# Will this change to a Trainium2 kernel pass its check?

The kernel runs 3 model parts in a row (jina, sd15, granite350) on the 8 cores of one Trainium2 chip. It is written with Tile and Bass and kept as a source tree under src/, which a build step joins into one file. The check builds it, runs it in the instruction-level simulator with the race detector on, and compares the outputs with a reference. The source before the change passes.

## The change

~~~diff
--- a/src/common/consts.py
+++ b/src/common/consts.py
@@ -10,17 +10,26 @@
     c.eye, c.ones = r.place("eye", [128, 128]), r.place("ones", [128, 128])
     c.ramp = r.place("ramp", [128, 128], F32)
     c.sign = r.place("sign", [128, 1], F32)
+    c.sign_row, c.own_row = r.place("sign_row", [1, 1], F32), r.place("own_row", [1, 4])
     c.eps = {e: r.place(f"eps{e}", [128, 1], F32) for e in (1e-05, 1e-06)}
     c.raw = [r.place(f"vec_raw{i}", [128, 128]) for i in range(2)]
     c.vec = [r.place(f"vec{i}", [128, 128], F32) for i in range(2)]
     return c
 def load_own(k):
-    sign = k.nc.inline_tensor(np.repeat(np.array([[1.0], [-1.0]], np.float32), 128, axis=1), name="sign_table")
-    slope = k.ins["jina_slope"][:].partition_broadcast(128)
+    c = k.const
+    sign = k.nc.inline_tensor(np.array([[1.0], [-1.0]], np.float32), name="sign_table")
     k.stream.load("load_own", [
-        (k.const.sign, k.const.sign[:], sign[bass.ds(k.parity, 1), :].rearrange("a p -> p a")),
-        (k.jina.slope_b, k.jina.slope_b[:], slope),
+        (c.sign_row, c.sign_row[:], sign[bass.ds(k.parity, 1), :]), (c.own_row, c.own_row[:, 0:3], k.ins["jina_slope"][:].unsqueeze(0)),
     ])
+def spread_own(k, bank):
+    c, slope = k.const, k.jina.slope
+    with Section(k, "own", c.sign_row, c.own_row, c.ones, c.sign, slope, bank) as s:
+        d = s.dve(k.dve.tensor_copy(out=c.own_row[:, 3:4], in_=c.sign_row[:]))
+        k.pe.wait_ge(s.DVE, d)
+        n = s.pe(k.pe.matmul(bank[:, 0:4], lhsT=c.ones[0:1, :], rhs=c.own_row[:], start=True, stop=True))
+        k.dve.wait_ge(s.PE, n)
+        s.dve(k.dve.tensor_scalar(out=slope[:], in0=bank[:, 0:3], scalar1=-1.0, scalar2=None, op0=ALU.mult))
+        s.dve(k.dve.tensor_copy(out=c.sign[:], in_=bank[:, 3:4]))
 def make(k):
     c = k.const
     with Section(k, "consts", *c.eps.values()) as s:
--- a/src/granite/load.py
+++ b/src/granite/load.py
@@ -8,8 +8,8 @@
     return w, w[:], k.ins[f"granite350_w_{name}"][:, :].rearrange(TILED, p=128)
 def past_keys(k, half, after):
     k.stream.load("g_load_keys", _past(k, "k", k.granite.past)[2 * half : 2 * half + 2], after=after)
-def past_values(k, after):
-    k.stream.load("g_load_values", _past(k, "v", k.granite.values), after=after)
+def past_values(k, first, last, after):
+    k.stream.load("g_load_values", _past(k, "v", k.granite.values)[first:last], after=after)
 def weights(k, names, after):
     t = k.granite
     tensors = {"q": t.wq, "k": t.wk, "v": t.wv, "o": t.wo, "gate": t.w_gate, "up": t.w_up, "down": t.w_down}
--- a/src/jina/attend.py
+++ b/src/jina/attend.py
@@ -12,9 +12,7 @@
         s.act(k.act.activation(out=t.gap[:, 1, :], in_=t.gap[:, 1, :], func=ACT.Abs, bias=k.const.sign[:]))
 def biases(k):
     t = k.jina
-    with Section(k, "j_bias", t.gap, t.slope, t.slope_b, *t.bias) as s:
-        d = s.dve(k.dve.tensor_scalar(out=t.slope[:], in0=t.slope_b[:], scalar1=-1.0, scalar2=None, op0=ALU.mult))
-        k.dve.wait_ge(s.DVE, d)
+    with Section(k, "j_bias", t.gap, t.slope, *t.bias) as s:
         for c in range(3):
             s.dve(k.dve.tensor_scalar(out=t.bias[c][:], in0=t.gap[:], scalar1=t.slope[:, c : c + 1], scalar2=None, op0=ALU.mult))
 def window(slot):
@@ -25,15 +23,17 @@
         for i, slot in enumerate(p.part.slots) for c in range(3)
     ]
 def scores(k, u, bank):
-    t, b = k.jina, u.b
+    t = k.jina
     rows = slice(64, 128) if u.c == 1 else slice(0, 64)
     q, key = (t.q_c, t.k_c) if u.c == 2 else (t.q_ab, t.k_ab)
-    both = lambda ap: ap.rearrange("p (a j) -> p a j", a=2)
-    with Section(k, "j_scores", q, key, t.bias[u.c], t.s[b], t.low[b]) as s:
+    with Section(k, "j_scores", q, key, bank) as s:
         for lo, hi in ((0, 512), (512, 768)):
             last = k.pe.matmul(bank[:, lo:hi], lhsT=q[rows, 128 * u.slot : 128 * u.slot + 128], rhs=key[rows, lo:hi], start=True, stop=True)
-        n = s.pe(last)
-        k.dve.wait_ge(s.PE, n)
+        s.pe(last)
+def weigh(k, u, bank):
+    t, b = k.jina, u.b
+    both = lambda ap: ap.rearrange("p (a j) -> p a j", a=2)
+    with Section(k, "j_weigh", t.bias[u.c], t.s[b], t.low[b]) as s:
         d = s.dve(k.dve.tensor_tensor_reduce(
             out=both(t.s[b][:]), in0=both(bank[:, 0:768]), in1=t.bias[u.c][:, :, window(u.slot)],
             scale=-1.0, scalar=3.0e38, op0=ALU.add, op1=ALU.min, accum_out=t.low[b][:],
@@ -42,14 +42,16 @@
         k.act.wait_ge(s.DVE, d)
         a = s.act(k.act.activation(out=t.p[b][:], in_=t.s[b][:], func=ACT.Exp, bias=t.low[b][:], scale=-1.0, accum_out=t.sum[b][:]))
         s.out(s.ACT, a, t.p[b], t.sum[b])
+def invert(k, u):
+    t, b, diag = k.jina, u.b, k.jina.diag[u.d]
+    with Section(k, "j_invert", t.sum[b], t.inv[b], diag, k.const.eye) as s:
+        d = s.dve(k.dve.reciprocal(out=t.inv[b][:], in_=t.sum[b][:]))
+        k.dve.wait_ge(s.DVE, d)
+        s.dve(k.dve.tensor_scalar(out=diag[:], in0=k.const.eye[:], scalar1=t.inv[b][:], scalar2=None, op0=ALU.mult))
 def turn(k, u):
     t, b, b4, b5, pt, diag = k.jina, u.b, k.ps.b4, k.ps.b5, k.jina.pt[u.d], k.jina.diag[u.d]
-    with Section(k, "j_turn", pt, t.sum[b], t.inv[b], k.const.eye) as s:
+    with Section(k, "j_turn", pt) as s:
         at = lambda j: slice(128 * j, 128 * j + 128)
-        d = s.dve(k.dve.reciprocal(out=t.inv[b][:], in_=t.sum[b][:]))
-        k.dve.wait_ge(s.DVE, d)
-        d = s.dve(k.dve.tensor_scalar(out=diag[:], in0=k.const.eye[:], scalar1=t.inv[b][:], scalar2=None, op0=ALU.mult))
-        k.pe.wait_ge(s.DVE, d)
         for j in range(4):
             last = mm.turn(k, b4[:, at(j)], t.p[b][:, at(j)], diag[:])
         n = s.pe(last)
--- a/src/jina/load.py
+++ b/src/jina/load.py
@@ -9,7 +9,10 @@
     x = k.ins["jina_x"][:, :].rearrange("(s p two) f -> two s p f", two=2, p=128)
     mine, other = (x[bass.ds(at, 1)][0] for at in (k.parity, k.sp.snap(1 - k.parity)))
     slots = [(t.x[i], t.x[i][:], (mine if i < 3 else other)[i % 3]) for i in range(6)]
-    k.stream.load("j_load_x", [*slots, _weight(k, t.wq, "q"), _weight(k, t.wv, "v")])
+    k.stream.load("j_load_x", slots)
+def others(k):
+    t = k.jina
+    k.stream.load("j_load_wqv", [_weight(k, t.wq, "q"), _weight(k, t.wv, "v")])
 def own(k):
     t, ins = k.jina, k.ins
     loads, at = [], 0
--- a/src/jina/plan.py
+++ b/src/jina/plan.py
@@ -26,7 +26,6 @@
     third = r.place("j_s2", [128, D], F32), r.place("j_p2", [128, D])
     r.used = after
     t.slope = r.place("j_slope", [128, 3], F32)
-    t.slope_b = r.place("j_slope_b", [128, 3])
     t.bias = [r.place(f"j_bias{c}", [128, 2, 640], F32) for c in range(3)]
     t.k_ab, t.k_c = r.place("j_k_ab", [128, D]), r.place("j_k_c", [64, D])
     t.q_ab, t.q_c = r.place("j_q_ab", [128, 384]), r.place("j_q_c", [64, 384])
--- a/src/jina/qkv.py
+++ b/src/jina/qkv.py
@@ -6,6 +6,10 @@
     t = k.jina
     with Section(k, "j_turn_x", *t.x, t.x_t, k.const.eye, k.ps.P0, k.ps.P1) as s:
         _turn(k, s)
+def keys(k):
+    t = k.jina
+    with Section(k, "j_keys", t.x_t, t.wk, k.ps.P0) as s:
+        s.pe(_features(k, k.ps.P0, t.wk, 0, 128, 768))
 def project(k):
     t, ps = k.jina, k.ps
     used = (t.x_t, t.wq, t.wk, t.wv, t.k_ab, t.k_c, t.q_ab, t.q_c, t.v, k.const.vec[0], ps.P0, ps.P1, ps.b4, ps.b5, ps.b6, ps.b7)
@@ -32,8 +36,6 @@
 def _project(k, s):
     t, ps = k.jina, k.ps
     col = lambda name, i, rows: vectors.column(k, name, i, rows)
-    n = s.pe(_features(k, ps.P0, t.wk, 0, 128, 768))
-    k.dve.wait_ge(s.PE, n)
     s.dve(k.dve.tensor_scalar(out=t.k_ab[:], in0=ps.P0[:, 0:768], scalar1=col("jina_b_k", 0, 128), scalar2=None, op0=ALU.add))
     n = s.pe(_features(k, ps.b4, t.wq, 0, 128, 384))
     k.dve.wait_ge(s.PE, n)
--- a/src/schedule.py
+++ b/src/schedule.py
@@ -41,7 +41,7 @@
     warm(k, pair, 3, 512)
 def _begin(k):
     name = lambda layer: [n for n, _ in layer]
-    t = k.jina
+    t, ps = k.jina, k.ps
     j_load.keys(k)
     consts.make(k)
     k.dve.memset(k.sd15.wcq[:, :, 640:688], 0.0)
@@ -52,128 +52,133 @@
     k.parity = k.sp.snap(k.pid & 1)
     j_load.positions(k)
     consts.load_own(k)
+    j_load.others(k)
     vectors.load(k, name(jina.VECTORS)[:3], "act")
     ffn.table(k, ffn.LOGS)
-    warm(k, k.ps.b7, 10)
+    warm(k, ps.b7, 10)
     vectors.load(k, name(jina.VECTORS)[3:], "sp")
+    j_qkv.turn(k)
+    j_qkv.keys(k)
+    consts.spread_own(k, ps.b6)
     j_attend.gaps(k)
-    j_qkv.turn(k)
-    vectors.make(k, 0, k.ps.b7)
+    vectors.make(k, 0, ps.b7)
     vectors.load(k, name(sd15.VECTORS + granite.VECTORS), "act")
     j_load.own(k)
     s_load.memory(k)
     s_load.own(k, None)
     s_load.cross(k, None)
     g_keys.shift_table(k)
+    j_qkv.project(k)
     j_attend.biases(k)
-    j_qkv.project(k)
     g_load.past_keys(k, 0, None)
-    g_load.past_keys(k, 1, None)
 def _jina(k):
     t, ps = k.jina, k.ps
     crit, rest = t.crit, t.rest
-    a, b, c = j_attend.scores, j_attend.turn, j_attend.mix
+    s, x, r, b, c = (lambda i, *bank, f=f: f(k, u[i], *bank) for f in (j_attend.scores, j_attend.weigh, j_attend.invert, j_attend.turn, j_attend.mix))
     u = j_attend.units(crit, 0) + j_attend.units(rest, 3)
-    a(k, u[0], ps.P0), a(k, u[1], ps.P1), warm(k, ps.b6, 3), a(k, u[2], ps.P0), warm(k, ps.b6, 2)
-    b(k, u[0]), warm(k, ps.b6, 1), c(k, u[0]), b(k, u[1]), warm(k, ps.b6, 1), c(k, u[1]), b(k, u[2]), warm(k, ps.b6, 1), c(k, u[2])
+    s(0, ps.P0), s(1, ps.P1), x(0, ps.P0), x(1, ps.P1), s(2, ps.P0), r(0), r(1), b(0), x(2, ps.P0)
+    c(0), b(1), r(2), c(1), b(2), c(2)
     exchange.scatter(k, crit.mix_in[:], crit.mix[:])
     j_mixer.own_rows(k)
-    s_memory.make(k)
-    a(k, u[3], ps.P0), warm(k, ps.P1, 4, 512)
+    s(3, ps.P0), x(3, ps.P0), warm(k, ps.P1, 4, 512)
     j_mixer.project(k, crit)
     _norm(k, j_mixer.job(k, crit, "a"), ps.P1)
     exchange.gather(k, crit.all[:], crit.x1_b[:].rearrange(FLAT))
-    exchange.gather(k, k.sd15.cross[:], k.sd15.pack[:], "side")
     ffn.table(k, ffn.TANH)
     j_mixer.add_bias(k, crit)
-    a(k, u[4], ps.P0), a(k, u[5], ps.P1), b(k, u[3]), c(k, u[3]), b(k, u[4]), c(k, u[4]), a(k, u[6], ps.P0)
+    r(3), b(3), s(4, ps.P0), x(4, ps.P0), c(3), s(5, ps.P1), x(5, ps.P1), s(6, ps.P0), x(6, ps.P0)
     s_load.feed(k, crit.all)
+    g_load.past_keys(k, 1, None)
     banks = (ps.P1[:, 0:512], 0), (ps.P1[:, 512:1024], 1), (ps.b6[:], 2)
     ffn.whole(k, j_mixer.net(k, crit), (ps.P1, ps.b6), banks)
     ffn.table(k, ffn.LOGS)
     exchange.scatter(k, crit.sums[:], crit.all[:])
-    b(k, u[5]), a(k, u[7], ps.P0), c(k, u[5]), b(k, u[6]), c(k, u[6])
+    r(4), r(5), b(4), c(4), b(5), r(6), c(5), b(6), c(6)
     vectors.make(k, 1, ps.b4)
     j_mixer.total(k, crit)
     _norm(k, j_mixer.job(k, crit, "m"), ps.P1)
 def _sd15(k):
     t, ps, rest, crit = k.sd15, k.ps, k.jina.rest, k.jina.crit
     every, sums = t.all[:, :, 0:160], t.sums[:, :, 0:160]
-    a, b, c, u = j_attend.scores, j_attend.turn, j_attend.mix, j_attend.units(rest, 3)
+    u = j_attend.units(rest, 3)[4:]
+    s, x, r, b, c = (lambda i, *bank, f=f: f(k, u[i - 7], *bank) for f in (j_attend.scores, j_attend.weigh, j_attend.invert, j_attend.turn, j_attend.mix))
     net = j_mixer.net(k, rest)
     _norm(k, s_own.first_job(k, crit.y_t), ps.P1)
     exchange.gather(k, every, t.h[:].rearrange(FLAT))
-    b(k, u[4]), c(k, u[4]), a(k, u[5], ps.P0)
+    s(7, ps.P0), x(7, ps.P0), s(8, ps.P0), x(8, ps.P0), r(7), b(7), c(7)
     s_own.residual(k, crit.y_t)
-    rows_out.turn(k, crit.y_t, crit.y, 6, 32, ps.P0)
-    rows_out.send(k, "j_crit", crit.y, 32, 768, k.outs[0][0:256, :])
     s_own.scores(k)
-    b(k, u[5]), c(k, u[5])
+    g_load.weights(k, "q", t.qk)
+    r(8), b(8), c(8)
     exchange.scatter(k, rest.mix_in[:], rest.mix[:], "side")
-    g_load.weights(k, "qkv", t.qk)
     s_own.values(k)
     exchange.scatter(k, sums, every)
+    s_memory.make(k)
+    exchange.gather(k, k.sd15.cross[:], k.sd15.pack[:], "side")
+    rows_out.turn(k, crit.y_t, crit.y, 6, 32, ps.P0)
     j_mixer.project(k, rest)
-    norm.layer(k, j_mixer.job(k, rest, "a"))
-    exchange.gather(k, rest.all[:], rest.x1_b[:].rearrange(FLAT), "side")
-    g_load.weights(k, "o", t.sums)
+    g_load.weights(k, "kvo", t.sums)
     s_cross.total(k)
     _norm(k, s_cross.job(k, "c"), ps.P1)
-    ffn.table(k, ffn.TANH)
+    norm.center(k, j_mixer.job(k, rest, "a"))
     s_cross.add_bias(k, "sd15_b_co")
     s_cross.scores(k)
-    ffn.part_gate(k, net, 0)
+    norm.finish(k, j_mixer.job(k, rest, "a"))
+    exchange.gather(k, rest.all[:], rest.x1_b[:].rearrange(FLAT), "side")
     s_cross.values(k)
-    ffn.part_up(k, net, 0)
-    ffn.table(k, ffn.LOGS)
     s_cross.project(k)
     g_keys.rotation(k)
     _norm(k, s_cross.job(k, "m"), ps.P1)
     exchange.gather(k, every, t.h[:].rearrange(FLAT))
+    rows_out.send(k, "j_crit", crit.y, 32, 768, k.outs[0][0:256, :])
     ffn.table(k, ffn.TANH)
     s_cross.add_bias(k, "sd15_b_down")
     j_mixer.add_bias(k, rest)
-    ffn.part_gate(k, net, 1), ffn.part_up(k, net, 1)
-    g_load.past_values(k, t.all)
+    ffn.part_gate(k, net, 0), ffn.part_up(k, net, 0)
+    g_load.past_values(k, 0, 3, t.all)
     ffn.whole(k, s_feed.net(k), (ps.P1, ps.b6, ps.b7), ((ps.b7[:], 0), (ps.P1[:, 0:512], 0), (ps.P1[:, 512:1024], 1)))
     exchange.scatter(k, sums, every)
-    ffn.part_gate(k, net, 2), ffn.part_up(k, net, 2)
-    ffn.table(k, ffn.LOGS)
-    g_keys.turn(k, 0)
+    ffn.part_gate(k, net, 1), ffn.part_up(k, net, 1)
+    g_load.past_values(k, 3, 4, t.sums)
+    g_load.weights(k, ("gate", "up", "down"), None)
     s_feed.total(k)
 def _granite(k):
     t, ps, rest, crit = k.granite, k.ps, k.jina.rest, k.jina.crit
     every, sums = t.all[:, :, 0:128], t.sums[:, :, 0:128]
     net = j_mixer.net(k, rest)
     g_project.start(k, k.sd15.y_t)
+    ffn.table(k, ffn.LOGS)
     norm.rms(k, g_project.job(k, "a"))
-    g_keys.turn(k, 1), g_keys.turn(k, 2)
-    g_load.weights(k, ("gate", "up", "down"), k.sd15.y_t)
-    rows_out.turn(k, k.sd15.y_t, k.sd15.y, 5, 32, ps.P0)
-    rows_out.send(k, "s", k.sd15.y, 32, 640, k.outs[1][:, :])
+    for i in range(3):
+        g_keys.turn(k, i)
     g_project.project(k)
     for i in range(3, 8):
         g_keys.turn(k, i)
+    ffn.table(k, ffn.TANH)
     g_attend.scores(k)
-    warm(k, ps.P0, 4)
+    ffn.part_gate(k, net, 2)
     g_attend.weights(k)
-    warm(k, ps.P0, 2)
+    ffn.part_up(k, net, 2)
     g_attend.values(k)
-    for m in range(6):
-        ffn.part_down(k, net, m)
-    exchange.scatter(k, rest.sums[:], rest.all[:], "side")
+    rows_out.turn(k, k.sd15.y_t, k.sd15.y, 5, 32, ps.P0)
+    rows_out.send(k, "s", k.sd15.y, 32, 640, k.outs[1][:, :])
+    ffn.table(k, ffn.LOGS)
     g_feed.out_project(k)
     norm.rms(k, g_project.job(k, "m"))
     exchange.gather(k, every, t.h[:].rearrange(FLAT))
     ffn.table(k, ffn.TANH)
+    for m in range(6):
+        ffn.part_down(k, net, m)
     ffn.whole(k, g_feed.net(k), (ps.P1, ps.b6, ps.b7), ((ps.b6[:], 0), (ps.b7[:], 0)))
     exchange.scatter(k, sums, every)
+    exchange.scatter(k, rest.sums[:], rest.all[:], "side")
     ffn.table(k, ffn.LOGS)
+    warm(k, ps.P1, 5)
+    g_feed.total(k)
+    rows_out.turn(k, t.y_t, t.y, 8, 16, ps.P1)
+    rows_out.send(k, "g", t.y, 16, 1024, k.outs[2][:, :], parity=False, stream=None)
     j_mixer.total(k, rest)
     norm.layer(k, j_mixer.job(k, rest, "m"))
     rows_out.turn(k, rest.y_t, rest.y, 6, 64, ps.P0)
-    g_feed.total(k)
-    rows_out.turn(k, t.y_t, t.y, 8, 16, ps.P0)
-    rows_out.send(k, "g", t.y, 16, 1024, k.outs[2][:, :], parity=False, stream=None)
     rows_out.send(k, "j_rest", rest.y, 64, 768, k.outs[0][256:768, :])
 
~~~

## Review

The diff moves loads, splits score and turn sections, replaces a broadcast load with a matmul, and reorders four functions of src/schedule.py (_begin, _jina, _sd15, _granite). The first question is which files make up src and how the tree is laid out.

~~~text
$ wc -l src/*
    1 src/NAME
  206 src/build.py
   50 src/common/arena.py
   37 src/common/consts.py
   11 src/common/ctx.py
   12 src/common/exchange.py
  101 src/common/ffn.py
    7 src/common/mm.py
   51 src/common/norm.py
   19 src/common/rows_out.py
   27 src/common/section.py
   19 src/common/softmax.py
   26 src/common/stream.py
   40 src/common/vectors.py
    7 src/common/warm.py
   89 src/granite/attend.py
    9 src/granite/config.py
   31 src/granite/feed.py
   36 src/granite/keys.py
   16 src/granite/load.py
   34 src/granite/plan.py
   46 src/granite/project.py
   85 src/jina/attend.py
   22 src/jina/config.py
   24 src/jina/load.py
   55 src/jina/mixer.py
   56 src/jina/plan.py
   55 src/jina/qkv.py
    8 src/main.py
  178 src/schedule.py
   12 src/sd15/config.py
   69 src/sd15/cross.py
   20 src/sd15/feed.py
   21 src/sd15/load.py
   20 src/sd15/memory.py
   77 src/sd15/own.py
   33 src/sd15/plan.py
 1610 total
~~~

The listing gave src/common as the place of section, stream, exchange and arena helpers. This look is to find out what the arena defines, through its non-empty lines.

~~~text
$ grep -rnE . src/common/arena.py
1:from types import SimpleNamespace
2:from concourse import mybir
3:F32, BF16 = mybir.dt.float32, mybir.dt.bfloat16
4:SIZE = 212768
5:BANK = 512
6:KB = 1024
7:MAP = {
8:    "const": (0, 6),
9:    "jina_weights": (6, 27),
10:    "granite_feed": (6, 12),
11:    "jina_rows": (33, 60),
12:    "jina_attn": (93, 66),
13:    "sd15_rows": (93, 6.25),
14:    "granite_past": (99.25, 16),
15:    "granite_wq": (119, 16),
16:    "granite_wo": (135, 16),
17:    "granite_wkv": (151, 8),
18:    "sd15_weights": (159, 31),
19:    "granite_values": (159, 16),
20:    "granite_rows": (176, 13),
21:    "granite_rotation": (206, 1.75),
22:    "granite_keys": (190, 16),
23:    "sd15_memory": (190, 6),
24:}
25:class Region:
26:    def __init__(self, arena, start, size):
27:        self.arena, self.start, self.size, self.used = arena, start, size, 0
28:    def place(self, name, shape, dtype=BF16):
29:        nbytes = 4 if dtype == F32 else 2
30:        for n in shape[1:]:
31:            nbytes *= n
32:        at = self.used
33:        self.used = -(-(at + nbytes) // 32) * 32
34:        assert self.used <= self.size, f"{name}: {self.used} bytes, the region has {self.size}"
35:        return self.arena.nc.alloc_sbuf_tensor_at(name, list(shape), dtype, offset=self.arena.base + self.start + at)
36:class Arena:
37:    def __init__(self, nc):
38:        self.nc = nc
39:        self.base = -(-nc.sbuf_base // 32) * 32
40:        nc.alloc_sbuf_tensor("arena", [128, SIZE], mybir.dt.uint8)
(50 lines in all)
~~~

The arena places tensors at fixed offsets in regions that overlap by map, so tensors of different parts can share bytes. This look is to find out how Section orders accesses.

~~~text
$ grep -rnE . src/common/section.py
1:class Section:
2:    def __init__(self, k, name, *used):
3:        self.used, self.ended, self.done, self.total = used, [], {}, {}
4:        self.PE, self.ACT, self.DVE, self.POOL = k.sems
5:        self._body = k.tc.tile_critical(name=name, done=self.done)
6:    def __enter__(self):
7:        self._body.__enter__()
8:        return self
9:    def __exit__(self, kind, *rest):
10:        if kind is None:
11:            for sem, n in self.total.items():
12:                self.done.setdefault((sem, n), []).extend(t[:] for t in self.used)
13:        return self._body.__exit__(kind, *rest)
14:    def out(self, sem, count, *tensors):
15:        self.done.setdefault((sem, count), []).extend(t[:] for t in tensors)
16:    def _count(self, sem, inst):
17:        inst.then_inc(sem, 1)
18:        self.total[sem] = self.total.get(sem, 0) + 1
19:        return self.total[sem]
20:    def pe(self, inst):
21:        return self._count(self.PE, inst)
22:    def act(self, inst):
23:        return self._count(self.ACT, inst)
24:    def dve(self, inst):
25:        return self._count(self.DVE, inst)
26:    def pool(self, inst):
27:        return self._count(self.POOL, inst)
~~~

Section passes a done map to tile_critical, keyed by semaphore and count, listing the tiles in used. Its counts start from zero in each section. This look is to find out what the docs state about tile_critical and done.

~~~text
$ grep -rnE 'tile_critical|manual_schedule|done' docs
(library or docs, not printed)
~~~

The grep pointed to docs/trainium-docs/programming-models/02-tile.md lines 118 to 176 for section waits. This look is to find out which accesses done covers and what happens to a tensor that a section uses without listing.

~~~text
$ cat -n docs/trainium-docs/programming-models/02-tile.md | sed -n '116,192p'
(library or docs, not printed)
~~~

Lines 147 to 180 showed that, with done=, an instruction of a body waits for earlier work on its own tensors, and that the drains stay if done omits a tensor written in the context or placed by alloc_sbuf_tensor_at. This look is to find out what the old score, turn and mix bodies list, and how their banks and s, p, diag slots are chosen.

~~~text
$ cat -n src/jina/attend.py | sed -n '1,80p'
1	from types import SimpleNamespace
2	from concourse import mybir
3	from src.common import mm, vectors
4	from src.common.section import Section
5	ACT, ALU = mybir.ActivationFunctionType, mybir.AluOpType
6	def gaps(k):
7	    t = k.jina
8	    with Section(k, "j_gaps", t.gap, k.const.sign) as s:
9	        n = s.pool(k.pool.iota(t.gap[:], [[0, 2], [2, 640]], base=-512, channel_multiplier=-2, allow_small_or_imprecise_dtypes=True))
10	        k.act.wait_ge(s.POOL, n)
11	        s.act(k.act.activation(out=t.gap[:, 0, :], in_=t.gap[:, 0, :], func=ACT.Abs))
12	        s.act(k.act.activation(out=t.gap[:, 1, :], in_=t.gap[:, 1, :], func=ACT.Abs, bias=k.const.sign[:]))
13	def biases(k):
14	    t = k.jina
15	    with Section(k, "j_bias", t.gap, t.slope, t.slope_b, *t.bias) as s:
16	        d = s.dve(k.dve.tensor_scalar(out=t.slope[:], in0=t.slope_b[:], scalar1=-1.0, scalar2=None, op0=ALU.mult))
17	        k.dve.wait_ge(s.DVE, d)
18	        for c in range(3):
19	            s.dve(k.dve.tensor_scalar(out=t.bias[c][:], in0=t.gap[:], scalar1=t.slope[:, c : c + 1], scalar2=None, op0=ALU.mult))
20	def window(slot):
21	    return slice(256 - 128 * slot, 640 - 128 * slot)
22	def units(p, first):
23	    return [
24	        SimpleNamespace(p=p, i=i, slot=slot, c=c, b=(first + 3 * i + c) % 3, d=(first + 3 * i + c) % 2)
25	        for i, slot in enumerate(p.part.slots) for c in range(3)
26	    ]
27	def scores(k, u, bank):
28	    t, b = k.jina, u.b
29	    rows = slice(64, 128) if u.c == 1 else slice(0, 64)
30	    q, key = (t.q_c, t.k_c) if u.c == 2 else (t.q_ab, t.k_ab)
31	    both = lambda ap: ap.rearrange("p (a j) -> p a j", a=2)
32	    with Section(k, "j_scores", q, key, t.bias[u.c], t.s[b], t.low[b]) as s:
33	        for lo, hi in ((0, 512), (512, 768)):
34	            last = k.pe.matmul(bank[:, lo:hi], lhsT=q[rows, 128 * u.slot : 128 * u.slot + 128], rhs=key[rows, lo:hi], start=True, stop=True)
35	        n = s.pe(last)
36	        k.dve.wait_ge(s.PE, n)
37	        d = s.dve(k.dve.tensor_tensor_reduce(
38	            out=both(t.s[b][:]), in0=both(bank[:, 0:768]), in1=t.bias[u.c][:, :, window(u.slot)],
39	            scale=-1.0, scalar=3.0e38, op0=ALU.add, op1=ALU.min, accum_out=t.low[b][:],
40	        ))
41	        s.out(s.DVE, d, bank)
42	        k.act.wait_ge(s.DVE, d)
43	        a = s.act(k.act.activation(out=t.p[b][:], in_=t.s[b][:], func=ACT.Exp, bias=t.low[b][:], scale=-1.0, accum_out=t.sum[b][:]))
44	        s.out(s.ACT, a, t.p[b], t.sum[b])
45	def turn(k, u):
46	    t, b, b4, b5, pt, diag = k.jina, u.b, k.ps.b4, k.ps.b5, k.jina.pt[u.d], k.jina.diag[u.d]
47	    with Section(k, "j_turn", pt, t.sum[b], t.inv[b], k.const.eye) as s:
48	        at = lambda j: slice(128 * j, 128 * j + 128)
49	        d = s.dve(k.dve.reciprocal(out=t.inv[b][:], in_=t.sum[b][:]))
50	        k.dve.wait_ge(s.DVE, d)
51	        d = s.dve(k.dve.tensor_scalar(out=diag[:], in0=k.const.eye[:], scalar1=t.inv[b][:], scalar2=None, op0=ALU.mult))
52	        k.pe.wait_ge(s.DVE, d)
53	        for j in range(4):
54	            last = mm.turn(k, b4[:, at(j)], t.p[b][:, at(j)], diag[:])
55	        n = s.pe(last)
56	        k.act.wait_ge(s.PE, n)
57	        a = s.act(k.act.copy(out=pt[:, 0:512], in_=b4[:]))
58	        for j in range(2):
59	            last = mm.turn(k, b5[:, at(j)], t.p[b][:, at(4 + j)], diag[:])
60	        n = s.pe(last)
61	        s.out(s.PE, n, t.p[b], diag)
62	        k.dve.wait_ge(s.PE, n)
63	        d = s.dve(k.dve.tensor_copy(out=pt[:, 512:768], in_=b5[:, 0:256]))
64	        s.out(s.ACT, a, b4)
65	        s.out(s.DVE, d, b5)
66	def mix(k, u):
67	    t, p, pt, half = k.jina, u.p, k.jina.pt[u.d], u.p.part.half
68	    bank = k.ps.b5 if u.c == 2 else k.ps.b7
69	    rows = slice(64, 128) if u.c == 1 else slice(0, 64)
70	    out = bank[0:64, 384:512] if u.c == 2 else bank[rows, 0:128]
71	    with Section(k, "j_mix", t.v, bank, *([k.const.vec[0], p.mix] if u.c else [])) as s:
72	        n = s.pe(mm.acc(k, out, ((t.v[:, j, 64 * u.c : 64 * u.c + 64], pt[:, 128 * j : 128 * j + 128]) for j in range(6))))
73	        s.out(s.PE, n, pt)
74	        if u.c == 0:
75	            return
76	        blocks = 128 // half
77	        dst = p.mix[:, blocks * u.i : blocks * (u.i + 1), :]
78	        split = lambda ap: ap.rearrange("p (s i) -> p s i", i=half)
79	        if u.c == 1:
80	            k.act.wait_ge(s.PE, n)
~~~

Line 41 lists bank at the DVE count, and lines 61 to 65 list p, diag, b4 and b5, so the split bodies still list these. This look is to find out which jina tensors share bytes, since the change removes j_slope_b.

~~~text
$ cat -n src/jina/plan.py | sed -n '1,56p'
1	from types import SimpleNamespace
2	from src.common.arena import F32
3	from src.jina.config import CRIT, D, HIDDEN, REST, TILES
4	def place(arena):
5	    t = SimpleNamespace(crit=SimpleNamespace(part=CRIT), rest=SimpleNamespace(part=REST))
6	    _attention(t, arena.region("jina_attn"))
7	    w = arena.region("jina_weights")
8	    t.wo_ab, t.wo_c = (w.place(f"j_wo_{x}", [128, 4, D]) for x in ("ab", "c"))
9	    t.w_gate, t.w_up = (w.place(f"j_w_{x}", [128, TILES, HIDDEN]) for x in ("gate", "up"))
10	    t.w_down = w.place("j_w_down", [128, HIDDEN // 128, D])
11	    r = arena.region("jina_rows")
12	    for p in (t.crit, t.rest):
13	        _rows(p, r)
14	        _feed(p, r)
15	    t.xo = r.place("j_xo", [96, D])
16	    t.xo_t = r.place("j_xo_t", [128, TILES, 96], F32)
17	    t.y_s = r.place("s_y", [32, 640])
18	    return t
19	def _attention(t, r):
20	    t.x = [r.place(f"j_x{i}", [128, D]) for i in range(6)]
21	    t.x_t = r.place("j_x_t", [128, TILES, D])
22	    t.wq, t.wk, t.wv = (r.place(f"j_w{x}", [128, TILES, 192]) for x in "qkv")
23	    at = r.used
24	    t.gap = r.place("j_gap", [128, 2, 640], F32)
25	    after, r.used = r.used, at
26	    third = r.place("j_s2", [128, D], F32), r.place("j_p2", [128, D])
27	    r.used = after
28	    t.slope = r.place("j_slope", [128, 3], F32)
29	    t.slope_b = r.place("j_slope_b", [128, 3])
30	    t.bias = [r.place(f"j_bias{c}", [128, 2, 640], F32) for c in range(3)]
31	    t.k_ab, t.k_c = r.place("j_k_ab", [128, D]), r.place("j_k_c", [64, D])
32	    t.q_ab, t.q_c = r.place("j_q_ab", [128, 384]), r.place("j_q_c", [64, 384])
33	    t.v = r.place("j_v", [128, 6, 192])
34	    t.s = [*(r.place(f"j_s{i}", [128, D], F32) for i in range(2)), third[0]]
35	    t.p = [*(r.place(f"j_p{i}", [128, D]) for i in range(2)), third[1]]
36	    t.pt = [r.place(f"j_pt{i}", [128, D]) for i in range(2)]
37	    t.diag = [r.place(f"j_diag{i}", [128, 128]) for i in range(2)]
38	    t.low, t.sum, t.inv = ([r.place(f"j_{x}{i}", [128, 1], F32) for i in range(3)] for x in ("low", "sum", "inv"))
39	def _rows(p, r):
40	    n, rows = p.part.name, p.part.rows
41	    p.mix = r.place(f"j_mix_{n}", [128, 8, rows])
42	    p.mix_in = r.place(f"j_mix_in_{n}", [128, 8, rows])
43	    p.x1 = r.place(f"j_x1_{n}", [128, TILES, rows], F32)
44	    p.x1_b = r.place(f"j_x1_b_{n}", [128, TILES, rows])
45	    p.all = r.place(f"j_all_{n}", [128, 8, TILES * rows])
46	    p.sums = r.place(f"j_sums_{n}", [128, 8, TILES * rows])
47	    p.y_t = r.place(f"j_y_t_{n}", [128, TILES, rows])
48	    p.y = r.place(f"j_y_{n}", [rows, D])
49	    p.z, p.c, p.w = (r.place(f"j_{x}_{n}", [128, TILES, rows], F32) for x in "zcw")
50	    p.z_b, p.q = (r.place(f"j_{x}_{n}", [128, TILES, rows]) for x in ("z_b", "q"))
51	    p.r = r.place(f"j_r_{n}", [128, 2, rows], F32)
52	def _feed(p, r):
53	    n, rows = p.part.name, p.part.count
54	    p.scratch = r.used
55	    p.big = [[r.place(f"j_f{i}{j}_{n}", [128, rows], F32) for i in range(3)] for j in range(2 if rows == 256 else 1)]
56	    p.hid = [r.place(f"j_hid{m}_{n}", [128, rows]) for m in range(3)]
~~~

Line 26 places j_s2 from j_gap's start and j_p2 right behind j_s2, and lines 30 on follow slope_b. The next open point is where granite's keys, values and weights lie relative to jina memory. This look is to find out the placements in the granite plan.

~~~text
$ grep -rnE . src/granite/plan.py
1:from types import SimpleNamespace
2:from src.common.arena import F32
3:from src.granite.config import B, D, HEADS, KV, PAIRS, TILES
4:def place(arena, jina):
5:    t = SimpleNamespace(all=jina.crit.all, sums=jina.crit.sums, big=jina.crit.big, hid=jina.crit.hid)
6:    t.wq = arena.region("granite_wq").place("g_wq", [128, TILES, D])
7:    w = arena.region("granite_wkv")
8:    t.wk, t.wv = (w.place(f"g_w{x}", [128, TILES, 256]) for x in "kv")
9:    f = arena.region("granite_feed")
10:    t.w_gate, t.w_up = (f.place(f"g_w_{x}", [128, TILES, 256]) for x in ("gate", "up"))
11:    t.w_down = f.place("g_w_down", [128, 2, D])
12:    past, keys, values = (arena.region(f"granite_{x}") for x in ("past", "keys", "values"))
13:    cut = lambda r, x: [r.place(f"g_{x}{i}", [128, PAIRS // 4, 128]) for i in range(4)]
14:    t.past = cut(past, "past")
15:    t.keys = cut(keys, "keys")
16:    t.values = cut(values, "values")
17:    t.wo = arena.region("granite_wo").place("g_wo", [128, TILES, D])
18:    r = arena.region("granite_rotation")
19:    t.rot, t.shift = r.place("g_rot", [128, 128]), r.place("g_shift", [128, 128], F32)
20:    t.q2 = r.place("g_q2", [128, 2, B, HEADS])
21:    _rows(t, arena.region("granite_rows"))
22:    return t
23:def _rows(t, r):
24:    t.x, t.w = (r.place(f"g_{x}", [128, TILES, B], F32) for x in "xw")
25:    t.q, t.h, t.mix, t.y_t = (r.place(f"g_{x}", [128, TILES, B]) for x in ("q", "h", "mix", "y_t"))
26:    t.r = r.place("g_r", [128, 2, B], F32)
27:    t.qkv = r.place("g_qkv", [128, 12, B])
28:    t.k_new, t.v_new = (r.place(f"g_{x}_new", [64, B, KV], F32) for x in "kv")
29:    t.prod = r.place("g_prod", [64, B * HEADS])
30:    t.st, t.pt = r.place("g_st", [128, 512]), r.place("g_pt", [128, 2, B, HEADS])
31:    t.diag = [r.place(f"g_diag{i}", [128, 128]) for i in range(2)]
32:    t.low, t.high = r.place("g_low", [128, 2], F32), r.place("g_high", [128, 2])
33:    t.p_new, t.inv, t.add, t.odd = (r.place(f"g_{x}", [64, B * HEADS], F32) for x in ("p_new", "inv", "add", "odd"))
34:    t.y = r.place("g_y", [B, D])
~~~

By the map g_wq starts at 26624 of jina_attn; weights maps "q" to g_wq, and it now precedes turn of unit 8. The other half of the question is how the check reports a read of bytes that another tensor overwrote. This look is to find out whether the libraries hold a diagnosis for reads of aliased or overwritten SBUF memory.

~~~text
$ grep -rnE '[Ss]tale|another tensor|other tensor'"'"'s|overwritten by|last written (by|through|as)' lib/concourse
(library or docs, not printed)
~~~

The library grep pointed to lines 461 and 462 of bass_interp_rust.pyi, about reads of bytes written through another tensor. This look is to find out whether that check is on by default.

~~~text
$ cat -n lib/concourse/bass_interp_rust.pyi | sed -n '452,472p'
(library or docs, not printed)
~~~

The stub lines bear on how a clobbered read is reported. This look is to find out granite's D and TILES, which set the size of g_wq and thus whether its bytes reach j_p2.

~~~text
$ grep -rnE 'D, |TILES|PAIRS|slots' src/granite/config.py
2:D, TILES, B, KV, GROUP, HEADS, HEAD, PAST, PAIRS = 1024, 8, 16, 4, 4, 16, 64, 256, 64
~~~

The size of g_wq decides the overlap, and the slot lists of jina decide unit 8's buffer. This look is to find out how many slots the rest part has, so that unit 8 takes b equal to 2.

~~~text
$ cat -n src/jina/config.py | sed -n '1,22p'
1	HEADS4, ALL = ("core_a", "core_b"), ("core_a", "core_b", "hbm")
2	D, TILES, HIDDEN, HEAD = 768, 6, 384, 64
3	EPS = 1e-05
4	SHARDS = {
5	    **{f"jina_w_{x}": (None, HEADS4) for x in "qkv"},
6	    **{f"jina_b_{x}": (HEADS4,) for x in "qkv"},
7	    "jina_slope": (HEADS4,),
8	    **{f"jina_w_{x}": (None, ALL) for x in ("gate", "up")},
9	    **{f"jina_b_{x}": (ALL,) for x in ("gate", "up")},
10	    "jina_w_down": (ALL, None),
11	}
12	VECTORS = [
13	    *((f"jina_b_{x}", (128, 64)) for x in "qkv"),
14	    *((f"jina_{x}", (128,) * 6) for x in ("b_o", "g_a", "b_a", "b_down", "g_m", "b_m")),
15	    *((f"jina_b_{x}", (128,) * 3) for x in ("gate", "up")),
16	]
17	class Part:
18	    def __init__(self, name, first, count, slots):
19	        self.name, self.first, self.count, self.slots = name, first, count, slots
20	        self.rows, self.half = count // 8, count // 16
21	CRIT = Part("crit", 0, 256, (0,))
22	REST = Part("rest", 256, 512, (1, 2))
~~~

REST has two slots, so unit 8 has b equal to 2. By plan sizes j_p2 lies at 28416 to 29952 of jina_attn. What does the check report when the g_wq load comes ahead of unit 8's turn?

## Verdict

1. The change splits the score and turn bodies, replaces the slope and sign broadcast by a matmul, and moves loads, feed parts, collectives and s_memory.make.
2. P0 in j_keys, bank, p, sum and diag in the split bodies are listed in done, so what later depends on their use there waits for the listed counts (attend.py lines 41 to 65; Tile page). Closed.
3. The risk that weighs most is j_p2. jina_attn starts at 93 KB; x 9216, x_t 9216 and three weights of 2304 put j_s2 at 25344 and j_p2 at 28416 to 29952. g_wq starts at 119 KB, offset 26624, with 16384 bytes, so it covers all of j_p2.
4. Unit 8 has b=(3+3+2)%3=2, so weigh writes j_p2. Before, weights("qkv") stood after that unit's turn and mix. Now weights("q", t.qk) precedes r(8), b(8), c(8).
5. By the Tile page, j_p2 and g_wq are aliases: alloc_sbuf_tensor_at places them on shared bytes under different names. Outside bodies and at their edges, Tile orders accesses to such a pair as it does overlapping accesses to a single tensor. The load thus comes after weigh, and turn reads j_p2 after g_wq overwrote it. By default the simulator's byte tracker raises when a read meets bytes whose last writer was a different tensor (bass_interp_rust.pyi).
6. Still open: banks in granite's attention and the pool queue of collectives were not read.

Forecast: bad read.

## The check

~~~text
tile_stack_jina_sd15_granite350.py: 35 modules, 1460 lines
E   concourse.bass_interp.WorkerFailure: Worker process crashed during simulation: 1 (exit code 1), 2 (exit code 1), 3 (exit code 1), 4 (exit code 1), 5 (exit code 1), 6 (exit code 1), 7 (exit code 1), 8 (exit code 1)
E   Worker 1 raised RuntimeError: Attempt to read data for sbuf tensor timed_kernel/j_p2_118 (id: 31) accessed memory that's potentially conflicting with
E     - timed_kernel/g_wq_233 (debug: Some(OpDebugInfo(OpDebugInfoData { op_name: None, tensorizer_id: None, filename: Some("tile_stack_jina_sd15_granite350.py"), lineno: Some(38), bass_funcname: Some("common_arena__Region.place"), kernel_name: Some("test_tile_stack_jina_sd15_granite350:timed_kernel"), 
E    [len(self.mem_ids) = 189]
E   caused by RuntimeError: in instruction I-1429: OpDebugInfo(OpDebugInfoData { op_name: None, tensorizer_id: None, filename: Some("tile_stack_jina_sd15_granite350.py"), lineno: Some(196), bass_funcname: Some("common_mm__turn"), kernel_name: Some("test_tile_stack_jina_sd15_granite350:timed_kernel"), 
E   (The other workers' errors are in this exception's `raised`, and on stderr.)
1 failed
~~~

## Finding the cause

The run raised on a read of j_p2 against g_wq, in mm.turn, as the overlap and order predicted. This look is to find out every line of src/schedule.py that loads granite weights or past rows, or runs the turn of units 7 and 8, in the changed source.

~~~text
$ grep -rnE 'g_load\.|[xrbc]\([78]\)|x\([78], |s_own\.(scores|values)|s_memory\.make' src/schedule.py
73:    g_load.past_keys(k, 0, None)
91:    g_load.past_keys(k, 1, None)
108:    s(7, ps.P0), x(7, ps.P0), s(8, ps.P0), x(8, ps.P0), r(7), b(7), c(7)
110:    s_own.scores(k)
111:    g_load.weights(k, "q", t.qk)
112:    r(8), b(8), c(8)
114:    s_own.values(k)
116:    s_memory.make(k)
120:    g_load.weights(k, "kvo", t.sums)
138:    g_load.past_values(k, 0, 3, t.all)
142:    g_load.past_values(k, 3, 4, t.sums)
143:    g_load.weights(k, ("gate", "up", "down"), None)
~~~

Line 111 loads g_wq and line 112 still turns unit 8, which is the order the error names. For the open item on banks, this look is to find out which banks part_gate and part_up use and list.

~~~text
$ cat -n src/common/ffn.py | sed -n '78,101p'
78	    src = bank[:, 0 : net.n * len(tiles)].rearrange("p (m r i) -> p m r i", m=len(tiles), r=8)
79	    dst = net.out[:, tiles[0] : tiles[-1] + 1]
80	    if on_act:
81	        k.act.wait_ge(s.PE, at)
82	        return s.act(k.act.mul(dst, src, 0.5))
83	    k.dve.wait_ge(s.PE, at)
84	    return s.dve(k.dve.tensor_scalar(out=dst, in0=src, scalar1=0.5, scalar2=None, op0=ALU.mult))
85	def part_gate(k, net, m):
86	    g, q, u = net.tmp[m % len(net.tmp)]
87	    with Section(k, "ffn_gate", net.every, net.gate, g, q, u, vectors.tile_of(k, f"{net.name}_b_gate"), k.ps.P0) as s:
88	        gate = k.ps.P0[:, 0:512]
89	        _gate(k, s, net, m, gate, s.pe(_acc(k, net, net.gate, m, gate)))
90	def part_up(k, net, m):
91	    with Section(k, "ffn_up", net.every, net.up, *net.tmp[m % len(net.tmp)], net.hid[m], vectors.tile_of(k, f"{net.name}_b_up"), k.ps.b4) as s:
92	        up = k.ps.b4[:]
93	        _up(k, s, net, m, up, s.pe(_acc(k, net, net.up, m, up)), None, None)
94	def part_down(k, net, m):
95	    bank = (k.ps.b4, k.ps.b5)[m % 2]
96	    with Section(k, "ffn_down", net.every, *net.hid, net.down, bank) as s:
97	        for unit in range(len(net.widths)):
98	            last = _sums(k, net, unit, (m,), bank[:])
99	        _leave(k, s, net, (m,), bank[:], s.pe(last), m % 2 == 0)
100	def total(k, parts, out):
101	    return mm.acc(k, out, ((k.const.eye[:], parts[:, r, :]) for r in range(8)))
~~~

The parts' banks are to be set against granite's attention, between whose stages the parts now run. This look is to find out which banks its scores, weights and values use and leave live.

~~~text
$ cat -n src/granite/attend.py | sed -n '8,87p'
8	def _views(k):
9	    ps = k.ps
10	    return SimpleNamespace(
11	        scores=ps.b7, new=ps.b6[0:64, 0:COLS], turned=ps.P1[:, 0:512], rows=ps.P1[:, 512:514], sums=ps.P1[0:64, 768:1024],
12	        mix=ps.P1[:, 0:512].rearrange("p (a i g) -> p a i g", a=2, g=4),
13	    )
14	def scores(k):
15	    t, ps, c, v = k.granite, k.ps, k.const, _views(k)
16	    with Section(k, "g_scores", *t.keys, t.q2, t.prod, t.st, *t.diag, t.low, t.high, c.eye, c.ones, ps.P1, ps.b6, ps.b7) as s:
17	        out = v.scores[:, 0:512].rearrange("p (a b h) -> p a b h", a=2, b=B)
18	        for i in range(PAIRS):
19	            b, h = divmod(i, KV)
20	            heads = slice(4 * h, 4 * h + 4)
21	            last = k.pe.matmul(out[:, :, b, heads], lhsT=t.keys[i // 16][:, i % 16, :], rhs=t.q2[:, :, b, heads], start=i == 0, stop=False, skip_group_check=True)
22	        n = s.pe(last)
23	        k.act.wait_ge(s.PE, n)
24	        a = s.act(k.act.copy(out=t.st[:], in_=v.scores[:]))
25	        for g in range(2):
26	            k.pe.matmul(v.rows[:, g : g + 1], lhsT=t.prod[:, 128 * g : 128 * g + 128], rhs=c.ones[0:64, 0:1], start=True, stop=True)
27	        k.pe.matmul(v.new, lhsT=c.ones[0:64, 0:64], rhs=t.prod[:], start=True, stop=False, skip_group_check=True)
28	        k.pe.wait_ge(s.ACT, a)
29	        for g in range(2):
30	            for parity in range(2):
31	                at = 256 * parity + 128 * g
32	                last = mm.turn(k, v.turned[:, 256 * g + 128 * parity :][:, 0:128], t.st[:, at : at + 128], c.eye[:])
33	        _maxima(k, s, s.pe(last), v.turned, v.rows)
34	def weights(k):
35	    t, ps, c, v = k.granite, k.ps, k.const, _views(k)
36	    with Section(k, "g_weights", *t.diag, t.pt, t.p_new, c.ones, ps.b6, ps.b7) as s:
37	        for g in range(2):
38	            for parity in range(2):
39	                at = 256 * parity + 128 * g
40	                last = k.pe.matmul(v.scores[:, at : at + 128], lhsT=c.ones[:], rhs=t.diag[g][:], start=False, stop=True, skip_group_check=True)
41	        n = s.pe(last)
42	        for g in range(2):
43	            last = k.pe.matmul(v.new[:, 128 * g : 128 * g + 128], lhsT=c.ones[:, 0:64], rhs=t.diag[g][:], start=False, stop=True, skip_group_check=True)
44	        m = s.pe(last)
45	        k.act.wait_ge(s.PE, n)
46	        a = s.act(k.act.activation(out=t.pt[:].rearrange("p a b h -> p (a b h)"), in_=v.scores[:], func=ACT.Exp, scale=SCALE))
47	        s.out(s.ACT, a, t.pt)
48	        k.act.wait_ge(s.PE, m)
49	        s.act(k.act.activation(out=t.p_new[:], in_=v.new, func=ACT.Exp, scale=SCALE))
50	def values(k):
51	    t, c, v = k.granite, k.const, _views(k)
52	    with Section(k, "g_values", *t.values, t.pt, t.p_new, t.inv, t.add, t.odd, t.v_new, t.mix, c.ones, k.ps.P1) as s:
53	        for i in range(PAIRS):
54	            b, h = divmod(i, KV)
55	            last = k.pe.matmul(v.mix[:, :, i], lhsT=t.values[i // 16][:, i % 16, :], rhs=t.pt[:, :, b, 4 * h : 4 * h + 4], start=True, stop=True)
56	        m = s.pe(last)
57	        n = s.pe(mm.acc(k, v.sums, ((c.ones[:, 0:64], t.pt[:, parity].rearrange("p b h -> p (b h)")) for parity in range(2))))
58	        _normalize(k, s, n, m, v.mix, v.sums)
59	def _maxima(k, s, at, turned, rows):
60	    t = k.granite
61	    k.dve.wait_ge(s.PE, at)
62	    d = s.dve(k.dve.tensor_reduce(out=t.low[:], in_=turned.rearrange("p (g n) -> p g n", g=2), axis=AX.X, op=ALU.max))
63	    k.dve.wait_ge(s.DVE, d)
64	    d = s.dve(k.dve.tensor_tensor(out=t.high[:], in0=t.low[:], in1=rows, op=ALU.max))
65	    k.dve.wait_ge(s.DVE, d)
66	    d = s.dve(k.dve.tensor_scalar(out=t.low[:], in0=t.high[:], scalar1=-1.0, scalar2=None, op0=ALU.mult))
67	    k.dve.wait_ge(s.DVE, d)
68	    for g in range(2):
69	        s.dve(k.dve.tensor_scalar(out=t.diag[g][:], in0=k.const.eye[:], scalar1=t.low[:, g : g + 1], scalar2=None, op0=ALU.mult))
70	def _normalize(k, s, n, m, mix, sums):
71	    t = k.granite
72	    value = t.v_new[:].rearrange("p b h -> p (b h)").unsqueeze(2).to_broadcast([64, 64, 4])
73	    quads = lambda ap: ap.rearrange("p (q g) -> p q g", g=4)
74	    d = s.dve(k.dve.tensor_tensor(out=quads(t.add[:]), in0=quads(t.p_new[:]), in1=value, op=ALU.mult))
75	    k.act.wait_ge(s.PE, m)
76	    a = s.act(k.act.copy(out=quads(t.odd[:]), in_=mix[64:128, 1]))
77	    k.dve.wait_ge(s.PE, m)
78	    k.dve.wait_ge(s.DVE, d)
79	    d = s.dve(k.dve.tensor_tensor(out=quads(t.add[:]), in0=mix[0:64, 0], in1=quads(t.add[:]), op=ALU.add))
80	    k.dve.wait_ge(s.PE, n)
81	    e = s.dve(k.dve.tensor_tensor(out=t.inv[:], in0=t.p_new[:], in1=sums, op=ALU.add))
82	    k.dve.wait_ge(s.DVE, e)
83	    e = s.dve(k.dve.reciprocal(out=t.inv[:], in_=t.inv[:]))
84	    k.dve.wait_ge(s.ACT, a)
85	    d = s.dve(k.dve.tensor_tensor(out=t.add[:], in0=t.odd[:], in1=t.add[:], op=ALU.add))
86	    k.dve.wait_ge(s.DVE, d)
87	    for w in range(2):
~~~

Those lines closed the bank question for attention: the feed parts use P0 and b4, while granite's scores, weights and values list P1, b6 and b7. Does the kernel pass when the g_wq load stands after unit 8's turn and mix?

The message names a read of j_p2 in mm.turn whose bytes were last written as g_wq. In jina_attn, j_p2 lies at 28416 to 29952, and g_wq starts at 26624 (119 KB less 93 KB) with 16384 bytes, so it covers all of j_p2. Unit 8 has b=(3+3+2)%3=2, so x(8) on line 108 of src/schedule.py writes its weights to j_p2. The change put g_load.weights(k, "q", t.qk) on line 111 ahead of r(8), b(8), c(8) on line 112; the old order had the load after that unit's turn and mix. By item 5 of the verdict, these accesses come in the order x(8), the load, then b(8). The load thus overwrites the weights before turn reads them, which the memory check refuses.

~~~diff
--- a/src/schedule.py
+++ b/src/schedule.py
@@ -108,8 +108,8 @@
     s(7, ps.P0), x(7, ps.P0), s(8, ps.P0), x(8, ps.P0), r(7), b(7), c(7)
     s_own.residual(k, crit.y_t)
     s_own.scores(k)
+    r(8), b(8), c(8)
     g_load.weights(k, "q", t.qk)
-    r(8), b(8), c(8)
     exchange.scatter(k, rest.mix_in[:], rest.mix[:], "side")
     s_own.values(k)
     exchange.scatter(k, sums, every)
~~~

The load of g_wq will wait for unit 8's turn, so j_p2 keeps its weights until it is read. The kernel likely passes; what remains less certain is the granite projection's banks and the order of the collectives, which were not read.

~~~text
tile_stack_jina_sd15_granite350.py: 35 modules, 1460 lines
Relative error of output 0 in the simulator: 3.980e-03
Relative error of output 1 in the simulator: 7.099e-03
Relative error of output 2 in the simulator: 7.398e-03
1 passed
~~~

The fix was run again with one part left out at a time (lines of the changed kernel):
- src/schedule.py:111: needed; without it: E   AssertionError: relative error 2.005783e-01 > 2e-2 in output 0
- src/schedule.py:112: needed; without it: E   concourse.bass_interp.WorkerFailure: Worker process crashed during simulation: 1 (exit code 1), 2 (exit code 1), 3 (exit code 1), 4 (exit code 1), 5 (exit code 1), 6 (exit code 1), 7 (exit code 1)

## Why

In src/schedule.py the change put g_load.weights(k, "q", t.qk) after x(8), which writes unit 8's weights to j_p2, and before b(8), which reads them. By the plans of jina and granite and the map in src/common/arena.py, j_p2 takes bytes 28416 to 29952 of jina_attn in each partition; g_wq starts at 26624 and takes 16384 bytes, so its load overwrote those weights. The failing run names a read of j_p2 in mm.turn, potentially conflicting with g_wq. The fix only swapped the load with the line r(8), b(8), c(8), and that run passed, so the two runs isolate this order. To carry away: with g_wq placed over j_p2, loading it between unit 8's write and read of j_p2 failed, while loading it after that unit's turn and mix held.

Read before the verdict: docs/trainium-docs/programming-models/02-tile.md:116-192, src/jina/attend.py:1-80, src/jina/plan.py:1-56, lib/concourse/bass_interp_rust.pyi:452-472, src/jina/config.py:1-22.
